# Will this change to a Trainium2 kernel pass its check?

The kernel runs 3 model parts in a row (electra, cnx2, lstm) on the 8 cores of one Trainium2 chip. It is written with Tile and Bass and kept as a source tree under src/, which a build step joins into one file. The check builds it, runs it in the instruction-level simulator with the race detector on, and compares the outputs with a reference. The source before the change passes.

## The change

~~~diff
--- a/src/electra/layer.py
+++ b/src/electra/layer.py
@@ -14,9 +14,10 @@
     spin(env, s, (2, 0), 3)
     marks = rows.mix_out(env, s)
     hid = ffn.up(env, s, marks, lambda: cnx2.diagonals(env, s, 0, 3, 7))
-    cnx2.cols(env, s, 1, (2, 0))
-    lstm.initial(env, s, (2, 1))
+    lstm.initial_rows(env, s)
     groups(s, env.nc.gpsimd, *by_pool(1))
     marks = ffn.down(env, s, hid)
     leave.turn(env, s, marks)
+    cnx2.cols(env, s, 1, (2, 0))
+    lstm.initial(env, s, (2, 1))
 
--- a/src/lstm/prepare.py
+++ b/src/lstm/prepare.py
@@ -4,14 +4,17 @@
 from src.common.arena import BF16
 from src.lstm.config import BATCH, MID, SLOTS, V, weight_slot
 Act = mybir.ActivationFunctionType
-def initial(env, s, bank):
+def initial_rows(env, s):
     nc, a = env.nc, env.arena
     env.stream.hold(nc.gpsimd, "l_h0")
     h0 = a["l_h0p"][:].rearrange("b (s c) -> b s c", s=SLOTS)
     m = s.pool(nc.gpsimd.tensor_copy(out=h0.rearrange("b s (q r) -> b s q r", r=8), in_=a["l_h0"][:].rearrange("b (r s q) -> b s q r", r=8, q=16)))
+    s.note("l_h0p", (s.pool, m))
     s.done(s.pool, m, "l_h0", "l_h0p")
-    ps = s.take(bank).bitcast(BF16)
-    s.pool.hold(nc.tensor, m)
+def initial(env, s, bank):
+    nc, a = env.nc, env.arena
+    h0, ps = a["l_h0p"][:].rearrange("b (s c) -> b s c", s=SLOTS), s.take(bank).bitcast(BF16)
+    s.need(nc.tensor, "l_h0p")
     for c in range(SLOTS):
         mm = nc.tensor.transpose(ps[:, BATCH * c:BATCH * c + BATCH], h0[:, weight_slot(c), :], a["ident"][0:BATCH, 0:BATCH])
     m = s.pe(mm)
~~~

## Review

The diff splits lstm.initial into initial_rows and initial, and moves cnx2.cols and the transposes behind leave.turn in src/electra/layer.py. This look opens that file: which calls stand between the old and the new places of the two moved calls?

~~~text
$ cat -n src/electra/layer.py | sed -n '1,40p'
1	from src.cnx2 import prepare as cnx2
2	from src.common.pe import spin
3	from src.electra import attend, ffn, leave, loads, qkv, rows
4	from src.lstm import prepare as lstm
5	def run(env, s, small, behind_mix, by_pool):
6	    issue, groups = env.stream.issue, env.stream.issue_groups
7	    env.stream.hold(env.nc.sync, "e_wv")
8	    issue(s, loads.second(env) + small)
9	    qkv.run(env, s)
10	    attend.run(env, s)
11	    issue(s, loads.third(env) + behind_mix(), gate=s.board["e_mix_sent"][0])
12	    rows.between(env, s)
13	    groups(s, env.nc.gpsimd, *by_pool(0))
14	    spin(env, s, (2, 0), 3)
15	    marks = rows.mix_out(env, s)
16	    hid = ffn.up(env, s, marks, lambda: cnx2.diagonals(env, s, 0, 3, 7))
17	    cnx2.cols(env, s, 1, (2, 0))
18	    lstm.initial(env, s, (2, 1))
19	    groups(s, env.nc.gpsimd, *by_pool(1))
20	    marks = ffn.down(env, s, hid)
21	    leave.turn(env, s, marks)
~~~

Between the old and new places stand groups at line 19, ffn.down at line 20 and leave.turn at line 21 of src/electra/layer.py. The call leave.turn, imported from src/electra/leave.py, now runs ahead of the moved calls: which banks, tiles and marks does it use?

~~~text
$ cat -n src/electra/leave.py | sed -n '1,60p'
1	from concourse import mybir
2	from concourse.alu_op_type import AluOpType as Op
3	from src.common.exchange import Mail
4	from src.common.pe import spin, transpose
5	from src.electra.config import A_ROWS, B_ROWS, HALO, KEEP, WIN
6	Act = mybir.ActivationFunctionType
7	def turn(env, s, marks):
8	    nc, a, ident, col, pe, act, dve, xb = env.nc, env.arena, env.arena["ident"], env.arena["col_a"], s.pe, s.act, s.dve, env.arena["c_xb"]
9	    for k in range(4):
10	        bank = (1 + k // 2, k % 2)
11	        ps = s.take(bank)[:, 0:WIN]
12	        dve.hold(nc.tensor, marks[k])
13	        m = pe(transpose(env, ps, a["e_nx"][0:WIN, 128 * k:128 * k + 128], ident[0:WIN, 0:WIN]))
14	        spin(env, s, (3, 1), 0 if k < 3 else 3)
15	        if k % 2:
16	            pe.hold(nc.scalar, m)
17	            s.give(bank, act, act(nc.scalar.activation(xb[:, k, :], ps, Act.Identity, bias=col[:, 12 + k:13 + k], scale=col[:, 8 + k:9 + k])))
18	        else:
19	            pe.hold(nc.vector, m)
20	            s.give(bank, dve, dve(nc.vector.tensor_scalar(out=xb[:, k, :], in0=ps, scalar1=col[:, 8 + k:9 + k], scalar2=col[:, 12 + k:13 + k], op0=Op.mult, op1=Op.add)))
21	    act.hold(nc.vector, act.n)
22	    dve.hold(nc.vector, dve.n)
23	    s.need(nc.vector, "edge")
24	    for i, edge in enumerate((slice(0, HALO), slice(WIN - HALO, WIN))):
25	        dve(nc.vector.tensor_scalar(out=xb[:, 0:4, edge], in0=xb[:, 0:4, edge], scalar1=a["edge"][:, i:i + 1], scalar2=None, op0=Op.mult))
26	    s.note("c_xb", (dve, dve.n))
27	    s.done(pe, pe.n, "e_nx")
28	    s.done(act, act.n, "col_a")
29	    s.done(dve, dve.n, "col_a")
30	class Share:
31	    def __init__(self, env):
32	        self.env, self.mail, self.i = env, Mail(env, "e_y0"), 0
33	    def quarter(self, s):
34	        i, self.i = self.i, self.i + 1
35	        a, cols = self.env.arena, slice(128 * i, 128 * i + 128)
36	        s.need(self.env.nc.gpsimd, "e_y0")
37	        self.mail.send(self.env, a["e_y0all"][:, :, cols], a["e_y0"][:, cols], "repeat", "R p f -> S p R f")
38	        if i == 3:
39	            self.mail.close(s, ["e_y0all"], ["e_y0"])
40	def store(env):
41	    nc, a, y = env.nc, env.arena, env.outs[0]
42	    al = a["e_y0all"]
43	    nc.sync.dma_start(out=y[256:640, :].rearrange("(r p) d -> p r d", p=B_ROWS), in_=al[HALO:HALO + B_ROWS, :, :])
44	    nc.sync.dma_start(out=y[0:256, :].rearrange("(r p) d -> p r d", p=A_ROWS), in_=al[WIN:KEEP, :, :])
~~~

In src/electra/leave.py, leave.turn takes banks (1,0), (1,1), (2,0), (2,1), reads col_a columns 8 to 15 at lines 17 and 20, and marks col_a done at lines 28 and 29. Where is col_a placed, written and read across src, and does cnx2.cols, moved behind, write it?

~~~text
$ grep -rnE 'col_a|col_b|def cols|columns\.|\.cols\(|l_h0|lstm\.initial|"e_nx"' src
src/electra/layer.py:17:    cnx2.cols(env, s, 1, (2, 0))
src/electra/layer.py:18:    lstm.initial(env, s, (2, 1))
src/electra/rows.py:12:    columns.turn(env, s, "e_stage", 16, (0, 1), "col_a")
src/electra/rows.py:17:    prepare.cols(env, s, 0, (0, 1))
src/electra/rows.py:20:    nc, a, t, nx, dve = env.nc, env.arena, env.arena["e_t"], env.arena["e_nx"], s.dve
src/electra/rows.py:58:    m = pool(nc.gpsimd.tensor_tensor(out=x1[:], in0=a["e_nx"][:], in1=vec[:, 1, :], op=Op.mult))
src/electra/plan.py:11:    ("e_res", (KEEP, D), BF16), ("e_stage", (16, 128), BF16), ("col_a", (128, 16), F32),
src/electra/plan.py:21:    ("e_t", (KEEP, D), F32), ("e_stats", (KEEP, 24), F32), ("e_nx", (KEEP, D), BF16),
src/electra/leave.py:8:    nc, a, ident, col, pe, act, dve, xb = env.nc, env.arena, env.arena["ident"], env.arena["col_a"], s.pe, s.act, s.dve, env.arena["c_xb"]
src/electra/leave.py:13:        m = pe(transpose(env, ps, a["e_nx"][0:WIN, 128 * k:128 * k + 128], ident[0:WIN, 0:WIN]))
src/electra/leave.py:27:    s.done(pe, pe.n, "e_nx")
src/electra/leave.py:28:    s.done(act, act.n, "col_a")
src/electra/leave.py:29:    s.done(dve, dve.n, "col_a")
src/electra/ffn.py:12:    nc, a, ident, col, pe, act, dve = env.nc, env.arena, env.arena["ident"], env.arena["col_a"], s.pe, s.act, s.dve
src/electra/ffn.py:14:    s.need(nc.scalar, "col_a")
src/electra/ffn.py:19:        m = pe(transpose(env, ps, a["e_nx"][:, 128 * k:128 * k + 128], ident[0:KEEP, 0:KEEP]))
src/electra/ffn.py:66:    m = pool(nc.gpsimd.tensor_tensor(out=a["e_y0"][:], in0=a["e_nx"][:], in1=vec[:, 4, :], op=Op.mult))
src/electra/ffn.py:71:    s.done(s.dve, s.dve.n, "e_t", "e_stats", "e_mv", "e_nx")
src/electra/ffn.py:72:    s.done(pool, pool.n, "e_vec", "e_bias", "e_x1", "e_nx", "e_y0")
src/cnx2/prepare.py:5:def cols(env, s, b, bank):
src/cnx2/prepare.py:7:    columns.turn(env, s, f"c_stage{b}", COLS, bank, f"c_col{b}", f"c_colb{b}")
src/cnx2/loads.py:6:    return columns.loads(env, f"c_stage{b}", v)
src/schedule.py:21:    groups(s, nc.gpsimd, eloads.residual(env), eloads.rows(env), columns.loads(env, "e_stage", eloads.vectors(env)))
src/lstm/plan.py:10:    ("l_h0", (BATCH, H), BF16), ("l_h0p", (BATCH, H), BF16), ("l_c0", (128, V), BF16), ("l_hT", (128, STEPS + 1, SLOTS * BATCH), BF16),
src/lstm/prepare.py:9:    env.stream.hold(nc.gpsimd, "l_h0")
src/lstm/prepare.py:10:    h0 = a["l_h0p"][:].rearrange("b (s c) -> b s c", s=SLOTS)
src/lstm/prepare.py:11:    m = s.pool(nc.gpsimd.tensor_copy(out=h0.rearrange("b s (q r) -> b s q r", r=8), in_=a["l_h0"][:].rearrange("b (r s q) -> b s q r", r=8, q=16)))
src/lstm/prepare.py:12:    s.done(s.pool, m, "l_h0", "l_h0p")
src/lstm/prepare.py:24:    s.done(s.pe, m, "l_h0p")
src/lstm/prepare.py:35:    columns.turn(env, s, "l_staged", 27, (3, 1), "l_col", "l_colb")
src/lstm/loads.py:6:    return [Load("l_h0", a["l_h0"][:], ins["lstm_h0"]),
~~~

The grep shows col_a written by columns.turn at src/electra/rows.py:12; the moved cols goes at src/cnx2/prepare.py:7 to c_col and c_colb tiles of its own, so col_a is not its target. This look opens that file: what else does cols issue, and what does it mark done?

~~~text
$ cat -n src/cnx2/prepare.py | sed -n '1,40p'
1	from concourse.alu_op_type import AluOpType as Op
2	from src.cnx2.config import COL, COLS, KT, MT
3	from src.common import columns, fold
4	from src.common.views import repeat, spread
5	def cols(env, s, b, bank):
6	    nc, a, col = env.nc, env.arena, env.arena[f"c_col{b}"]
7	    columns.turn(env, s, f"c_stage{b}", COLS, bank, f"c_col{b}", f"c_colb{b}")
8	    m = s.dve(nc.vector.tensor_tensor(out=a[f"c_lsb{b}"][:], in0=col[:, COL["ls"]:COL["ls"] + KT], in1=col[:, COL["b_down"]:COL["b_down"] + KT], op=Op.mult))
9	    s.note(f"c_lsb{b}", (s.dve, m))
10	    s.done(s.dve, m, f"c_lsb{b}")
11	def diagonals(env, s, b, first, last):
12	    nc, a, colb = env.nc, env.arena, env.arena[f"c_colb{b}"]
13	    for j in range(first, last):
14	        m = s.dve(nc.vector.tensor_tensor(out=a[f"c_diag{b}"][:, KT * j:KT * j + KT, :], in0=repeat(a["ident"][:], KT),
15	                                          in1=spread(colb[:, KT * j:KT * j + KT], 128), op=Op.mult))
16	    s.note(f"c_diag{b}", (s.dve, m))
17	    s.done(s.dve, m, f"c_diag{b}", f"c_colb{b}", "ident")
18	def fold_up(env, s, b):
19	    nc, a, col, w = env.nc, env.arena, env.arena[f"c_col{b}"], env.arena[f"c_wup{b}"]
20	    env.stream.hold(nc.tensor, f"c_wup{b}")
21	    s.need(nc.tensor, f"c_colb{b}")
22	    fold.bias(env, s, w, KT, MT, a[f"c_colb{b}"][:, COL["b"]:COL["b"] + KT], col[:, COL["b_up"]:COL["b_up"] + MT], a[f"c_bup{b}"][:], (3, 1))
23	    m = fold.gain(env, s, w, col[:, COL["g"]:COL["g"] + KT], range(KT))
24	    s.note(f"c_wup{b}", (s.dve, m))
25	    s.done(s.pe, s.pe.n, f"c_colb{b}")
26	    s.done(s.dve, m, f"c_wup{b}", f"c_bup{b}", f"c_col{b}")
~~~

The last grep named columns.turn as a call of cols, through src/cnx2/prepare.py:7. This look opens src/common/columns.py: which engines does turn use, what does it wait on, and which marks does it note for later readers?

~~~text
$ cat -n src/common/columns.py | sed -n '1,40p'
1	from src.common.arena import BF16
2	from src.common.stream import Load
3	def loads(env, stage, vectors):
4	    row, out = 0, []
5	    for v in vectors:
6	        n = v.shape[0] // 128
7	        out.append(Load(stage, env.arena[stage][row:row + n, :], v.rearrange("(n c) -> n c", c=128)))
8	        row += n
9	    return out
10	def turn(env, s, stage, rows, bank, f32, bf16=None):
11	    nc, a = env.nc, env.arena
12	    ps = s.take(bank).bitcast(BF16)[:, 0:rows]
13	    if stage in env.stream.here:
14	        env.stream.hold(nc.tensor, stage)
15	    m = s.pe(nc.tensor.transpose(ps, a[stage][0:rows, :], a["ident"][0:rows, 0:rows]))
16	    s.pe.hold(nc.vector, m)
17	    for name in (f32, bf16) if bf16 else (f32,):
18	        m = s.dve(nc.vector.tensor_copy(out=a[name][:, 0:rows], in_=ps))
19	        s.note(name, (s.dve, m))
20	    s.give(bank, s.dve, m)
21	    s.done(s.pe, s.pe.n, stage, "ident", a.banks[bank[0]][:])
22	    s.done(s.dve, m, f32, *([bf16] if bf16 else []), a.banks[bank[0]][:])
23	    s.dve.hold(nc.vector, m)
~~~

The two files show cols taking a half bank, transposing on tensor, copying on vector, and noting c_col, c_colb and c_lsb. The ordering rests on take, give, need, note, done and hold, used there: in which files are these defined?

~~~text
$ grep -rnE 'def (take|give|need|note|done|hold|turn|spin|issue|issue_groups|initial|run|place|transpose|reset|close|release)\b|l_h0p|l_hT|c_lsb|c_col|c_stage|layer\.run|lstm\.initial' src
src/electra/layer.py:5:def run(env, s, small, behind_mix, by_pool):
src/electra/layer.py:18:    lstm.initial(env, s, (2, 1))
src/electra/leave.py:7:def turn(env, s, marks):
src/electra/attend.py:10:def run(env, s):
src/electra/attend.py:39:    def turn(n):
src/electra/qkv.py:7:def run(env, s):
src/electra/qkv.py:11:    def turn(t):
src/cnx2/layer.py:4:def run(env, s, loads):
src/cnx2/response.py:15:    gs = s.pool(nc.gpsimd.tensor_tensor(out=a["c_gs"][:, 0:MT], in0=a["c_size"][:], in1=a[f"c_col{b}"][:, COL["grn"]:COL["grn"] + MT], op=Op.mult))
src/cnx2/response.py:18:    s.done(s.pool, gs, "c_gs", "c_size", f"c_col{b}")
src/cnx2/finish.py:12:    s.need(nc.gpsimd, "c_x", f"c_lsb{b}")
src/cnx2/finish.py:13:    m = pool(nc.gpsimd.tensor_tensor(out=x[:], in0=x[:], in1=spread(a[f"c_lsb{b}"][:], WIN), op=Op.add))
src/cnx2/finish.py:17:    s.done(pool, pool.n, "c_x", "c_xb", f"c_lsb{b}", "edge")
src/cnx2/ffn.py:42:    w, evac, ls = a[f"c_wdown{b}"], [], a[f"c_col{b}"][:, COL["ls"]:COL["ls"] + KT]
src/cnx2/ffn.py:71:    s.done(act, act.n, "c_send", f"c_col{b}")
src/cnx2/ffn.py:72:    s.done(dve, dve.n, "c_send", f"c_col{b}")
src/cnx2/prepare.py:6:    nc, a, col = env.nc, env.arena, env.arena[f"c_col{b}"]
src/cnx2/prepare.py:7:    columns.turn(env, s, f"c_stage{b}", COLS, bank, f"c_col{b}", f"c_colb{b}")
src/cnx2/prepare.py:8:    m = s.dve(nc.vector.tensor_tensor(out=a[f"c_lsb{b}"][:], in0=col[:, COL["ls"]:COL["ls"] + KT], in1=col[:, COL["b_down"]:COL["b_down"] + KT], op=Op.mult))
src/cnx2/prepare.py:9:    s.note(f"c_lsb{b}", (s.dve, m))
src/cnx2/prepare.py:10:    s.done(s.dve, m, f"c_lsb{b}")
src/cnx2/prepare.py:12:    nc, a, colb = env.nc, env.arena, env.arena[f"c_colb{b}"]
src/cnx2/prepare.py:17:    s.done(s.dve, m, f"c_diag{b}", f"c_colb{b}", "ident")
src/cnx2/prepare.py:19:    nc, a, col, w = env.nc, env.arena, env.arena[f"c_col{b}"], env.arena[f"c_wup{b}"]
src/cnx2/prepare.py:21:    s.need(nc.tensor, f"c_colb{b}")
src/cnx2/prepare.py:22:    fold.bias(env, s, w, KT, MT, a[f"c_colb{b}"][:, COL["b"]:COL["b"] + KT], col[:, COL["b_up"]:COL["b_up"] + MT], a[f"c_bup{b}"][:], (3, 1))
src/cnx2/prepare.py:25:    s.done(s.pe, s.pe.n, f"c_colb{b}")
src/cnx2/prepare.py:26:    s.done(s.dve, m, f"c_wup{b}", f"c_bup{b}", f"c_col{b}")
src/cnx2/loads.py:6:    return columns.loads(env, f"c_stage{b}", v)
src/schedule.py:22:def run(env):
src/common/lines.py:9:    def hold(self, engine, mark):
src/common/lines.py:15:    def done(self, line, mark, *names):
src/common/lines.py:22:    def note(self, name, *marks):
src/common/lines.py:24:    def need(self, engine, *names):
src/common/lines.py:32:    def give(self, bank, line, mark):
src/common/lines.py:34:    def take(self, bank):
src/common/stream.py:10:    def issue(self, s, loads, gate=None):
src/common/stream.py:20:    def issue_groups(self, s, eng, *groups):
src/common/stream.py:30:    def hold(self, engine, *names, first=None):
src/common/columns.py:10:def turn(env, s, stage, rows, bank, f32, bf16=None):
(66 lines in all)
~~~

The grep places take, give, need, note, done and hold in src/common/lines.py, but 66 lines matched and those for l_h0p and l_hT were cut off. This look opens src/common/lines.py: does take wait for the last reader of a half bank only, does need drop its note, and when does done end a tile?

~~~text
$ cat -n src/common/lines.py | sed -n '1,50p'
1	from contextlib import contextmanager
2	class Line:
3	    def __init__(self, tc, name, step=1, fresh=False):
4	        self.sem, self.step, self.n, self.name = tc.alloc_semaphore(name, fresh=fresh), step, 0, name
5	    def __call__(self, inst):
6	        inst.then_inc(self.sem, self.step)
7	        self.n += self.step
8	        return self.n
9	    def hold(self, engine, mark):
10	        engine.wait_ge(self.sem, mark)
11	class Section:
12	    def __init__(self, env, done):
13	        self.env, self.done_at, self.board, self.credit = env, done, {}, {}
14	        self.pe, self.act, self.dve, self.pool = env.lines
15	    def done(self, line, mark, *names):
16	        whole = [self.env.arena[n][:] if isinstance(n, str) else self.env.arena.pair_of(n) for n in names]
17	        self.done_at.setdefault((line.sem, mark), []).extend(whole)
18	    def close_lines(self):
19	        for line in (*self.env.lines, *self.env.transfers):
20	            if line.n:
21	                self.done_at.setdefault((line.sem, line.n), [])
22	    def note(self, name, *marks):
23	        self.board[name] = marks
24	    def need(self, engine, *names):
25	        for name in names:
26	            for line, mark in self.board[name]:
27	                line.hold(engine, mark)
28	    def meet(self, *engines):
29	        for engine in engines:
30	            for line in self.env.lines:
31	                line.hold(engine, line.n)
32	    def give(self, bank, line, mark):
33	        self.credit[bank] = (line, mark)
34	    def take(self, bank):
35	        if bank in self.credit:
36	            line, mark = self.credit.pop(bank)
37	            line.hold(self.env.nc.tensor, mark)
38	        return self.env.arena.banks[bank[0]][:, bank[1], :]
39	@contextmanager
40	def section(env, name):
41	    done = {}
42	    with env.tc.tile_critical(name=name, done=done):
43	        sec = Section(env, done)
44	        yield sec
45	        sec.close_lines()
~~~

Lines 32 to 38 of src/common/lines.py show take popping the credit and waiting only on tensor if a credit exists; need at 24 to 27 leaves the note; done records a tile against a semaphore value. This look opens src/lstm/prepare.py, from the second hunk: which bank credit, writes and marks end lstm.initial?

~~~text
$ cat -n src/lstm/prepare.py | sed -n '1,60p'
1	from concourse import mybir
2	from concourse.alu_op_type import AluOpType as Op
3	from src.common import columns, fold
4	from src.common.arena import BF16
5	from src.lstm.config import BATCH, MID, SLOTS, V, weight_slot
6	Act = mybir.ActivationFunctionType
7	def initial(env, s, bank):
8	    nc, a = env.nc, env.arena
9	    env.stream.hold(nc.gpsimd, "l_h0")
10	    h0 = a["l_h0p"][:].rearrange("b (s c) -> b s c", s=SLOTS)
11	    m = s.pool(nc.gpsimd.tensor_copy(out=h0.rearrange("b s (q r) -> b s q r", r=8), in_=a["l_h0"][:].rearrange("b (r s q) -> b s q r", r=8, q=16)))
12	    s.done(s.pool, m, "l_h0", "l_h0p")
13	    ps = s.take(bank).bitcast(BF16)
14	    s.pool.hold(nc.tensor, m)
15	    for c in range(SLOTS):
16	        mm = nc.tensor.transpose(ps[:, BATCH * c:BATCH * c + BATCH], h0[:, weight_slot(c), :], a["ident"][0:BATCH, 0:BATCH])
17	    m = s.pe(mm)
18	    s.pe.hold(nc.vector, m)
19	    m2 = s.dve(nc.vector.tensor_copy(out=a["l_hT"][:, 0, :], in_=ps[:, 0:SLOTS * BATCH]))
20	    s.give(bank, s.dve, m2)
21	    env.stream.hold(nc.vector, "l_c0")
22	    last = s.dve(nc.vector.tensor_copy(out=a["l_gc"][:, V:2 * V], in_=a["l_c0"][:]))
23	    s.note("l_start", (s.dve, last))
24	    s.done(s.pe, m, "l_h0p")
25	    s.done(s.dve, last, "l_c0")
26	def mlp_columns(env, s):
27	    nc, a = env.nc, env.arena
28	    env.stream.hold(nc.vector, "l_stage")
29	    out, src = a["l_staged"], a["l_stage"]
30	    s.dve(nc.vector.tensor_copy(out=out[:], in_=src[:]))
31	    s.dve.hold(nc.vector, s.dve.n)
32	    m = s.dve(nc.vector.tensor_copy(out=out[0:2 * SLOTS, :].rearrange("n (q r) -> n q r", r=8), in_=src[0:2 * SLOTS, :].rearrange("n (r q) -> n q r", r=8)))
33	    s.dve.hold(nc.tensor, m)
34	    s.done(s.dve, m, "l_stage")
35	    columns.turn(env, s, "l_staged", 27, (3, 1), "l_col", "l_colb")
36	def mlp_bias(env, s):
37	    nc, a, col, colb = env.nc, env.arena, env.arena["l_col"], env.arena["l_colb"]
38	    env.stream.hold(nc.tensor, "l_wmup")
39	    s.need(nc.tensor, "l_colb")
40	    m = fold.bias(env, s, a["l_wmup"], SLOTS, 3, colb[:, 12:24], col[:, 24:27], a["l_bmup"][:], (3, 1))
41	    s.note("l_bmup", (s.dve, m), (s.pe, s.pe.n))
42	    s.done(s.pe, s.pe.n, "l_colb")
43	def mlp_gain(env, s, ks):
44	    a = env.arena
45	    s.need(env.nc.scalar, "l_bmup", "l_colb")
46	    for k in ks:
47	        w = a["l_wmup"][:, k, :]
48	        m = s.act(env.nc.scalar.activation(w, w, Act.Copy, scale=a["l_col"][:, k:k + 1]))
49	    for name in ("l_wmup", f"l_wmup_{ks[0]}"):
50	        s.note(name, (s.act, m))
51	    s.done(s.act, m, "l_wmup", "l_col")
52	def mlp_sums(env, s, ks, bank):
53	    nc, a = env.nc, env.arena
54	    ps = (s.take(bank) if ks[0] == 0 else a.banks[bank[0]][:, bank[1], :])[:, 0:MID]
55	    s.need(nc.tensor, f"l_wmup_{ks[0]}")
56	    for k in ks:
57	        mm = nc.tensor.matmul(ps, lhsT=a["ones"][:], rhs=a["l_wmup"][:, k, :], start=k == 0, stop=k == SLOTS - 1)
58	    if ks[-1] == SLOTS - 1:
59	        s.pe.hold(nc.vector, s.pe(mm))
60	        m = s.dve(nc.vector.tensor_scalar(out=a["l_sums"][:], in0=ps, scalar1=-1.0, scalar2=None, op0=Op.mult))
~~~

Lines 7 to 25 of src/lstm/prepare.py show initial giving its bank to vector, noting l_start and waiting for the l_c0 load on vector. src/schedule.py:22 defines run. What follows the electra layer in its section, and what does by_pool load there?

~~~text
$ cat -n src/schedule.py | sed -n '1,75p'
1	from src.cnx2 import layer as cnx2
2	from src.cnx2 import loads as cloads
3	from src.common import columns, constants, exchange
4	from src.common.lines import section
5	from src.common.map import place
6	from src.electra import layer as electra
7	from src.electra import leave
8	from src.electra import loads as eloads
9	from src.lstm import layer as lstm
10	from src.lstm import loads as lloads
11	from src.lstm import rows as lrows
12	def start(env, s):
13	    nc, groups = env.nc, env.stream.issue_groups
14	    x, small = eloads.first(env)
15	    env.stream.issue(s, x)
16	    env.read_core_index("sp")
17	    groups(s, nc.scalar, small[0:2], small[2:3], small[3:])
18	    constants.build(env, s, 3072)
19	    exchange.hello(env, s)
20	    env.read_core_index("pool")
21	    groups(s, nc.gpsimd, eloads.residual(env), eloads.rows(env), columns.loads(env, "e_stage", eloads.vectors(env)))
22	def run(env):
23	    place(env.arena)
24	    constants.identity(env)
25	    with section(env, "main") as s:
26	        start(env, s)
27	        thin = lambda queue, a, b: lloads.w_back(env, queue)[a:b]
28	        w0, w1 = (cloads.weights(env, b) for b in range(2))
29	        electra.run(env, s, cloads.small(env, 0),
30	                    lambda: w0[0:1] + thin("sp", 0, 18) + lloads.initial(env),
31	                    lambda i: ((lloads.state(env), cloads.small(env, 1)), (thin("pool", 18, 32),))[i])
32	        w_in, mlp = lloads.w_in(env), lloads.mlp(env)
33	        wo, up, md = mlp[0:8], mlp[8:16], mlp[16:19]
34	        pauses = [w0[1:] + wo[0:3], w1[0:1] + w_in[0:2] + up[0:2], w1[1:] + w_in[2:4], w_in[4:6] + wo[3:5], w_in[6:8] + wo[5:8] + up[2:4], [],
35	                  up[4:6] + lloads.mlp_small(env), up[6:8], md[0:1], md[1:2], md[2:3]]
36	        cnx2.run(env, s, pauses)
37	        posts = lstm.run(env, s, pauses)
38	        banks = [b[:] for b in env.arena.banks]
39	        for line in (s.pe, s.act, s.dve):
40	            s.done(line, line.n, *banks)
41	    leave.store(env)
42	    lrows.store(env)
43	    for p in posts:
44	        p.store()
~~~

Lines 25 to 37 of src/schedule.py put electra, cnx2 and lstm in one section; state and small(1) come by by_pool(0). The hazards are waits in cols or initial that ffn.down or leave.turn lost, overlaid l_h0p, c_stage1 and l_c0, and a bank credit. Which waits and half banks does src/electra/ffn.py, whose down is jumped, use?

~~~text
$ cat -n src/electra/ffn.py | sed -n '1,74p'
1	from concourse import mybir
2	from concourse.alu_op_type import AluOpType as Op
3	from src.common import tables
4	from src.common.pe import spin, transpose
5	from src.electra.config import D, KEEP
6	from src.electra.rows import normalize
7	Act = mybir.ActivationFunctionType
8	HALF = D // 2
9	GROUP = 4
10	BANKS = ((3, 0), (3, 1), (1, 0), (1, 1))
11	def up(env, s, marks, beside):
12	    nc, a, ident, col, pe, act, dve = env.nc, env.arena, env.arena["ident"], env.arena["col_a"], s.pe, s.act, s.dve
13	    evac = []
14	    s.need(nc.scalar, "col_a")
15	    for k in range(4):
16	        bank = (1 + k // 2, k % 2)
17	        ps = s.take(bank)[:, 0:KEEP]
18	        dve.hold(nc.tensor, marks[k])
19	        m = pe(transpose(env, ps, a["e_nx"][:, 128 * k:128 * k + 128], ident[0:KEEP, 0:KEEP]))
20	        spin(env, s, (3, 1), 0 if k < 3 else 3)
21	        if k % 2:
22	            pe.hold(nc.scalar, m)
23	            evac.append((act, act(nc.scalar.activation(a["e_nT"][:, k, :], ps, Act.Identity, bias=col[:, 4 + k:5 + k], scale=col[:, k:k + 1]))))
24	        else:
25	            pe.hold(nc.vector, m)
26	            evac.append((dve, dve(nc.vector.tensor_scalar(out=a["e_nT"][:, k, :], in0=ps, scalar1=col[:, k:k + 1], scalar2=col[:, 4 + k:5 + k], op0=Op.mult, op1=Op.add))))
27	        s.give(bank, *evac[k])
28	    tables.warm(env, s, Act.Gelu_apprx_tanh)
29	    beside()
30	    for line, m in evac:
31	        line.hold(nc.tensor, m)
32	    env.stream.hold(nc.tensor, "e_brow")
33	    done = []
34	    for g in range(4):
35	        bank = s.take(BANKS[g])
36	        env.stream.hold(nc.tensor, "e_wup", first=g + 1)
37	        for i in range(GROUP):
38	            m, ps = GROUP * g + i, bank[:, 128 * i:128 * i + KEEP]
39	            nc.tensor.matmul(ps, lhsT=a["e_brow"][:, 128 * m:128 * m + 128], rhs=a["ones"][:, 0:KEEP], start=True, stop=False)
40	            for k in range(4):
41	                mm = nc.tensor.matmul(ps, lhsT=a["e_wup"][:, k, 128 * m:128 * m + 128], rhs=a["e_nT"][:, k, :], start=False, stop=k == 3)
42	        mark = pe(mm)
43	        pe.hold(nc.scalar, mark)
44	        src = bank.rearrange("p (i c) -> p i c", i=GROUP)[:, :, 0:KEEP]
45	        done.append(act(nc.scalar.activation(a["e_hid"][:, GROUP * g:GROUP * g + GROUP, :], src, Act.Gelu_apprx_tanh)))
46	        s.give(BANKS[g], act, done[g])
47	    tables.warm(env, s, Act.Sqrt)
48	    s.done(pe, pe.n, "e_wup", "e_brow", "e_nT")
49	    s.done(act, act.n, "e_nT")
50	    s.done(dve, dve.n, "e_nT")
51	    return done
52	def down(env, s, hid):
53	    nc, a, vec, pe, pool = env.nc, env.arena, env.arena["e_vec"], s.pe, s.pool
54	    parts = []
55	    for half in range(2):
56	        env.stream.hold(nc.tensor, "e_wdown", first=half + 1)
57	        ps = s.take((0, half))[0:KEEP, 0:HALF]
58	        for k in range(16):
59	            if half == 0 and k % GROUP == 0:
60	                s.act.hold(nc.tensor, hid[k // GROUP])
61	            mm = nc.tensor.matmul(ps, lhsT=a["e_hid"][:, k, :], rhs=a["e_wdown"][:, k, HALF * half:HALF * half + HALF], start=k == 0, stop=k == 15)
62	        parts.append((ps, pe(mm)))
63	    spin(env, s, (3, 1), 2)
64	    marks = normalize(env, s, parts, "e_x1")
65	    s.dve.hold(nc.gpsimd, marks[-1])
66	    m = pool(nc.gpsimd.tensor_tensor(out=a["e_y0"][:], in0=a["e_nx"][:], in1=vec[:, 4, :], op=Op.mult))
67	    pool.hold(nc.gpsimd, m)
68	    s.note("e_y0", (pool, pool(nc.gpsimd.tensor_tensor(out=a["e_y0"][:], in0=a["e_y0"][:], in1=vec[:, 5, :], op=Op.add))))
69	    s.done(pe, pe.n, "e_hid", "e_wdown")
70	    s.done(s.act, s.act.n, "e_hid", "e_mv")
71	    s.done(s.dve, s.dve.n, "e_t", "e_stats", "e_mv", "e_nx")
72	    s.done(pool, pool.n, "e_vec", "e_bias", "e_x1", "e_nx", "e_y0")
73	    return marks
~~~

In src/electra/ffn.py, up gives (2,0) and (2,1) at line 27 and down takes (0,half) at line 57, so leave.turn finds credits. Open: overlaid memory, load waits behind groups, and e_x1 at normalize. Where does src/common, home of place and stream, put the moved tiles, and how do load marks wait?

~~~text
$ grep -rnE 'l_h0|c_stage|l_c0|l_gc|l_hT|c_col|c_lsb|"c_xb|here|transfers|gate|tile_pool|\.tile\(|self\.sem|first|slot' src/common
src/common/lines.py:4:        self.sem, self.step, self.n, self.name = tc.alloc_semaphore(name, fresh=fresh), step, 0, name
src/common/lines.py:6:        inst.then_inc(self.sem, self.step)
src/common/lines.py:10:        engine.wait_ge(self.sem, mark)
src/common/lines.py:19:        for line in (*self.env.lines, *self.env.transfers):
src/common/stream.py:8:        self.env, self.at, self.own, self.here = env, 0, 0, {}
src/common/stream.py:10:    def issue(self, s, loads, gate=None):
src/common/stream.py:12:        if gate and loads:
src/common/stream.py:13:            gate[0].hold(eng, gate[1])
src/common/stream.py:15:            slot, turn = self.at % RING, self.at // RING
src/common/stream.py:18:                eng.wait_ge(self.ring[slot], LOADED * turn)
src/common/stream.py:19:            self.start(s, eng, load, self.ring[slot], LOADED * (turn + 1))
src/common/stream.py:28:        self.here.setdefault(load.name, []).append((sem, count))
src/common/stream.py:30:    def hold(self, engine, *names, first=None):
src/common/stream.py:32:            last = {sem.num: (sem, count) for sem, count in self.here[name][:first]}
src/common/columns.py:13:    if stage in env.stream.here:
src/common/env.py:10:        self.transfers = []
src/common/exchange.py:7:        env.transfers.append(self.arrived)
src/common/exchange.py:12:        env.transfers.append(self.sent)
~~~

No placement of the tiles showed in src/common; stream.py lines 15 to 19 wait for a ring semaphore's earlier turn before reuse. Overlays and the group semaphores stay open. src/electra/ffn.py:64 passes e_x1 to normalize without waits carried from initial: does src/electra/rows.py order its read after the gpsimd write itself?

~~~text
$ cat -n src/electra/rows.py | sed -n '8,68p'
8	Act = mybir.ActivationFunctionType
9	HALF = D // 2
10	def between(env, s):
11	    nc, a, vec, pool = env.nc, env.arena, env.arena["e_vec"], s.pool
12	    columns.turn(env, s, "e_stage", 16, (0, 1), "col_a")
13	    edge_masks(env, s)
14	    env.stream.hold(nc.gpsimd, "e_vec")
15	    pool(nc.gpsimd.tensor_tensor(out=a["e_bias"][:], in0=vec[:, 2, :], in1=vec[:, 3, :], op=Op.add))
16	    s.done(pool, pool.n, "e_bias")
17	    prepare.cols(env, s, 0, (0, 1))
18	    prepare.diagonals(env, s, 0, 0, 3)
19	def normalize(env, s, parts, residual):
20	    nc, a, t, nx, dve = env.nc, env.arena, env.arena["e_t"], env.arena["e_nx"], s.dve
21	    for h in range(2):
22	        cols, src = slice(HALF * h, HALF * h + HALF), parts[h][0]
23	        s.pe.hold(nc.vector, parts[h][1])
24	        if residual:
25	            s.need(nc.vector, residual)
26	            m = dve(nc.vector.tensor_tensor(out=t[:, cols], in0=src, in1=a["e_x1"][:, cols], op=Op.add))
27	            s.give((0, h), dve, m)
28	            dve.hold(nc.vector, m)
29	            src = t[:, cols]
30	        m = norm.row_chunk_stats(env, s, a["e_stats"], h, src)
31	    dve.hold(nc.tensor, m)
32	    spin(env, s, (3, 1), 2)
33	    m = norm.row_scale(env, s, a["e_stats"], 2, a["e_mv"][:], EPS)
34	    dve.hold(nc.vector, m)
35	    src = lambda k: t[:, 128 * k:128 * k + 128] if residual else parts[k // 2][0][:, 128 * (k % 2):128 * (k % 2) + 128]
36	    marks = [norm.row_normal(env, s, nx[:, 128 * k:128 * k + 128], src(k), a["e_mv"]) for k in range(4)]
37	    for h in range(0 if residual else 2):
38	        s.give((0, h), dve, marks[2 * h + 1])
39	    return marks
40	def mix_out(env, s):
41	    nc, a, vec, x1, pe, pool = env.nc, env.arena, env.arena["e_vec"], env.arena["e_x1"], s.pe, s.pool
42	    parts = []
43	    env.stream.hold(nc.tensor, "e_wo", "e_res", "e_vec")
44	    bank = [s.take((0, half))[0:KEEP, 0:HALF] for half in range(2)]
45	    for half in range(2):
46	        cols = slice(HALF * half, HALF * half + HALF)
47	        nc.tensor.matmul(bank[half], lhsT=a["ident"][0:KEEP, 0:KEEP], rhs=a["e_res"][:, cols], start=True, stop=False)
48	        nc.tensor.matmul(bank[half], lhsT=a["ident"][0:KEEP, 0:KEEP], rhs=vec[:, 0, cols], start=False, stop=False)
49	    s.need(nc.tensor, "e_mixR")
50	    for half in range(2):
51	        for h in range(HEADS):
52	            mm = nc.tensor.matmul(bank[half], lhsT=a["e_mixR"][:, h, :], rhs=a["e_wo"][:, h, HALF * half:HALF * half + HALF], start=False, stop=h == HEADS - 1)
53	        parts.append((bank[half], pe(mm)))
54	    spin(env, s, (3, 1), 2)
55	    s.done(pe, pe.n, "e_mixR", "e_wo", "e_res", "e_vec", "ident")
56	    marks = normalize(env, s, parts, None)
57	    s.dve.hold(nc.gpsimd, marks[-1])
58	    m = pool(nc.gpsimd.tensor_tensor(out=x1[:], in0=a["e_nx"][:], in1=vec[:, 1, :], op=Op.mult))
59	    pool.hold(nc.gpsimd, m)
60	    s.note("e_x1", (pool, pool(nc.gpsimd.tensor_tensor(out=x1[:], in0=x1[:], in1=a["e_bias"][:], op=Op.add))))
61	    return marks
~~~

Lines 24 to 30 of src/electra/rows.py answer yes: normalize calls need on e_x1, noted at line 60, before its read at line 26. Tile overlays in memory and group semaphores beyond stream.py line 19 were not shown and stay open. Does the changed kernel pass the check?

## Verdict

1. The change keeps the l_h0 to l_h0p copy on gpsimd ahead of groups, but puts cnx2.cols and the transposes of lstm.initial behind leave.turn.
2. l_h0p: before, tensor held the copy's mark m directly. Now initial_rows notes (s.pool, m), and need (lines.py 24-27) waits for the same mark. Both calls share s in layer.run; done still names gpsimd and tensor.
3. Half banks: before, leave.turn took (2,0) and (2,1) from the vector credits of cols and initial. Now it takes those of ffn.up (ffn.py 27); ffn.down takes (0,half). Then leave.py 17 and 20 give (2,1) with the scalar mark and (2,0) with the vector mark, and take (lines.py 34-38) makes tensor hold them before cols and initial write. Both give back to vector.
4. Lost incidental waits: ffn.down reads e_x1 on vector, and normalize has its own need (rows.py 25). Its overwrite of e_nx follows tensor's marks (rows.py 23). leave.turn holds ffn.down's marks.
5. Orders: tensor waits on vector and scalar work issued earlier and on the earlier copy; no line read makes leave.turn wait for the moved calls. columns.py 16 and 23 keep cols' own waits.
6. Open: tile placement, where an overlay could matter with longer lives of c_stage1 and l_h0p, and the group semaphores. The heaviest risk, the half banks, is closed; the open ones likely hold.

Forecast: passes.

## The check

~~~text
tile_stack_electra_cnx2_lstm.py: 41 modules, 1699 lines
Relative error of output 0 in the simulator: 4.166e-03
Relative error of output 1 in the simulator: 5.172e-03
Relative error of output 2 in the simulator: 6.088e-03
1 passed
~~~

## What the pass rests on

The check passed with relative errors 4.166e-03, 5.172e-03 and 6.088e-03, which answers the question but not why. The half banks weighed most; leave.py:17 reads (2,1) on scalar ahead of the moved transposes. Does the check fail when lstm.initial takes that half bank without waiting for its credit?

In src/lstm/prepare.py, take(bank) for (2,1) makes tensor wait for the scalar mark given at src/electra/leave.py:17 for k = 3, the activation that reads this half bank into c_xb. Now initial stands behind leave.turn, so its transposes overwrite that half bank next. The credit of (2,0), which cols takes, is the vector mark of k = 2, and the l_h0p mark is gpsimd's; in the lines read, neither follows the scalar read. Without the wait, tensor's write and scalar's read of (2,1) are unordered, and the race detector should report RaceCondition.

~~~diff
--- a/src/lstm/prepare.py
+++ b/src/lstm/prepare.py
@@ -13,7 +13,7 @@
     s.done(s.pool, m, "l_h0", "l_h0p")
 def initial(env, s, bank):
     nc, a = env.nc, env.arena
-    h0, ps = a["l_h0p"][:].rearrange("b (s c) -> b s c", s=SLOTS), s.take(bank).bitcast(BF16)
+    h0, ps = a["l_h0p"][:].rearrange("b (s c) -> b s c", s=SLOTS), a.banks[bank[0]][:, bank[1], :].bitcast(BF16)
     s.need(nc.tensor, "l_h0p")
     for c in range(SLOTS):
         mm = nc.tensor.transpose(ps[:, BATCH * c:BATCH * c + BATCH], h0[:, weight_slot(c), :], a["ident"][0:BATCH, 0:BATCH])
~~~

Data race: the build likely succeeds and the run should stop with RaceCondition on PSUM half bank (2,1), between tensor's transposes in lstm.initial and the scalar activation at src/electra/leave.py:17.

~~~text
tile_stack_electra_cnx2_lstm.py: 41 modules, 1699 lines
E   concourse.bass_interp.WorkerRaceCondition: Worker process crashed during simulation: 1 (exit code 1), 2 (exit code 1), 3 (exit code 1), 4 (exit code 1), 5 (exit code 1), 6 (exit code 1), 7 (exit code 1), 8 (exit code 1)
E   Worker 1 raised bass_rust.PsumBankConflict: PSUM bank conflict (core 0): PE WRITE(pair2) and the earlier Activation READ(pair2) both use PSUM bank 5, partitions 0-31, and nothing orders them: the earlier instruction is Activation instruction #33 and engine PE is only synchronized with Activation instructions through #31. Two engines may not access one 2048-byte PSUM bank within the same 32-partition quadrant at the same time, reads included and whether or not their bytes overlap (here partitions 0-127 on Activation and 0-127 on PE): the bank is one single-ported RAM per partition and the hardware does not arbitrate. On trn2 the NEFF runs to completion and NRT reports TRAINIUM_NC_ERROR_TYPE_PSUM_COLLISION (NRT_EXEC_COMPLETED_WITH_ERR, code 1004), a colliding read can return corrupted data and a colliding Activation or DVE write is mostly dropped; measured for every pairing of a PE write, an Activation read or write and a DVE read or write in one block, clean across quadrants and across banks. Order the two with a semaphore wait, or put them on different banks. (neuron-cc's schedul
E   Prior Instruction I-1002 : ACT Activation wait:S[pe]>=43 out=[dt.bfloat16@timed_kernel/c_xb_119_set+162:[[324, 128], [1, 54]]] in=[dt.float32@pair2_set+512:[[1024, 128], [1, 54]], dt.float32@timed_kernel/col_a_172_set+15:[[16, 128], [1, 1]], dt.float32@timed_kernel/col_a_172_set+11:[[16, 128], [1, 1]], 0] func=ActivationFunctionType.Identity  update:S[act]++1 layer=timed_kernel
E   Current Instruction I-1017 :  PE Matmult wait:S[pool]>=8 out=[dt.bfloat16@pair2_set+1024:[[2048, 128], [1, 32]]] in=[dt.bfloat16@timed_kernel/ident_96_set:[[128, 32], [1, 32]], dt.bfloat16@timed_kernel/l_h0p_154_set:[[1536, 32], [1, 128]]] start_tensor_calc=True stop_tensor_calc=True is_transpose=True tile_size=(32, 128) tile_position=(0, 0)  layer=timed_kernel
E   Prior READ AP: PhysicalAccessPattern(ap=[[1024, 128], [1, 54]], offset=512, dtype=dt.float32, dynamic_ap_info=None, memref='pair2', memsetref='pair2_set', shape_register=None, bass_ap=None)
E   Current WRITE AP: PhysicalAccessPattern(ap=[[2048, 128], [1, 32]], offset=1024, dtype=dt.bfloat16, dynamic_ap_info=None, memref='pair2', memsetref='pair2_set', shape_register=None, bass_ap=None)
E   Prior Instruction Traceback:
E     File "test_sim_stack_electra_cnx2_lstm.py", line 1161, in test_tile_stack_electra_cnx2_lstm
E       _rtest()
E     File "test_sim_stack_electra_cnx2_lstm.py", line 867, in test_tile_stack_electra_cnx2_lstm
E       _ret = tile_stack_electra_cnx2_lstm_kernel(tc, ins, outs)
E     File "src/main.py:13, in tile_stack_electra_cnx2_lstm_kernel
E       schedule__run(common_env__Env(tc, ins, outs))
E     File "src/schedule.py:29, in schedule__run
E       electra_layer__run(env, s, cnx2_loads__small(env, 0),
E     File "src/electra/layer.py:20, in electra_layer__run
E       electra_leave__turn(env, s, marks)
E     File "src/electra/leave.py:17, in electra_leave__turn
E       s.give(bank, act, act(nc.scalar.activation(xb[:, k, :], ps, electra_leave__Act.Identity, bias=col[:, 12 + k:13 + k], scale=col[:, 8 + k:9 + k])))
E   Current Instruction Traceback:
E     File "test_sim_stack_electra_cnx2_lstm.py", line 1161, in test_tile_stack_electra_cnx2_lstm
E       _rtest()
E     File "test_sim_stack_electra_cnx2_lstm.py", line 867, in test_tile_stack_electra_cnx2_lstm
E       _ret = tile_stack_electra_cnx2_lstm_kernel(tc, ins, outs)
E     File "src/main.py:13, in tile_stack_electra_cnx2_lstm_kernel
E       schedule__run(common_env__Env(tc, ins, outs))
E     File "src/schedule.py:29, in schedule__run
E       electra_layer__run(env, s, cnx2_loads__small(env, 0),
E     File "src/electra/layer.py:22, in electra_layer__run
E       lstm_prepare__initial(env, s, (2, 1))
E     File "src/lstm/prepare.py:19, in lstm_prepare__initial
E       mm = nc.tensor.transpose(ps[:, lstm_config__BATCH * c:lstm_config__BATCH * c + lstm_config__BATCH], h0[:, lstm_config__weight_slot(c), :], a["ident"][0:lstm_config__BATCH, 0:lstm_config__BATCH])
E   (The other workers' errors are in this exception's `raised`, and on stderr.)
1 failed
~~~

## Why

After the change, the transposes of lstm.initial write half (2,1) of the PSUM tile pair2 behind leave.turn, whose scalar activation for k = 3 reads that half into c_xb. At src/electra/leave.py:17 give records the scalar mark, and take (src/common/lines.py:34-38) makes tensor wait for it ahead of the transposes. With this take alone replaced by direct indexing, worker 1 raised PsumBankConflict on PSUM bank 5: PE was synchronized with Activation through instruction #31, while the read was #33. The runs do not isolate the note and need of l_h0p, the vector credit of (2,0) or the tile placement.

In these runs, the kernel passed where lstm.initial obtained (2,1) through take, and failed where it wrote that half behind leave.turn's scalar read without take.

Read before the verdict: src/electra/layer.py:1-40, src/electra/leave.py:1-60, src/cnx2/prepare.py:1-40, src/common/columns.py:1-40, src/common/lines.py:1-50, src/lstm/prepare.py:1-60, src/schedule.py:1-75, src/electra/ffn.py:1-74, src/electra/rows.py:8-68.
